# Will this change to a Trainium2 kernel pass its check?

The kernel runs 3 model parts in a row (whispe, codegen350, persimmon) on the 8 cores of one Trainium2 chip. It is written with Tile and Bass and kept as a source tree under src/, which a build step joins into one file. The check builds it, runs it in the instruction-level simulator with the race detector on, and compares the outputs with a reference. The source before the change passes.

## The change

~~~diff
--- a/src/codegen350/norm_in.py
+++ b/src/codegen350/norm_in.py
@@ -5,7 +5,7 @@
     x, box = y0[:, :, b * C.BLOCK : (b + 1) * C.BLOCK], env.exchange.inbox
     sums = env.arena.bank(bank, [P, 2, C.BLOCK], F32, "c_ln")
     send = lambda _: env.exchange.gather(box.h[b][:].rearrange("p r k i -> p r (k i)"), st.h_own[:, b, :, :].rearrange("p k i -> p (k i)"))
-    yield from norm_columns(env, pool, sums, {0: st.h_own[:, b, :, :]}, x, x, C.EPS, send)
+    yield from norm_columns(env, pool, sums, {0: st.h_own[:, b, :, :]}, x, C.EPS, send)
     bias = st.cols.col("b_down").unsqueeze(2).broadcast_to([P, C.KT, C.BLOCK])
     env.nc.gpsimd.tensor_tensor(st.resid[:, b, :, :], x, bias, op=ALU.add)
 
--- a/src/common/consts.py
+++ b/src/common/consts.py
@@ -1,6 +1,6 @@
 from concourse.masks import make_causal_mask, make_identity
 from src.common.env import ALU, BF16, F32, P
-MASKED = -1e30
+MASKED = -(2.0**100)
 class Consts:
     def __init__(self, env, pool):
         nc, self.pool = env.nc, pool
@@ -10,6 +10,8 @@
         make_causal_mask(nc, self.mask[:], mask_val=MASKED)
         self.ones = pool.tile([P, P], BF16, name="ones")
         nc.vector.memset(self.ones[:], 1.0)
+        self.ones_f32 = pool.tile([P, P], F32, name="ones_f32")
+        nc.vector.memset(self.ones_f32[:], 1.0)
         self.zeros = pool.tile([P, 512], BF16, name="zeros")
         nc.vector.memset(self.zeros[:], 0.0)
         self.spare, self.one = (pool.tile([P, 1], F32, name=n) for n in ("spare", "one"))
--- a/src/common/norms.py
+++ b/src/common/norms.py
@@ -13,14 +13,15 @@
         env.nc.scalar.activation(out, turned, ACT.Identity, bias=bias, scale=gain)
     else:
         env.nc.vector.tensor_scalar(out, turned, gain, bias, op0=ALU.mult, op1=ALU.add)
-def norm_columns(env, pool, sums, outs, x, x_bf16, eps, sent, then=ACT.Gelu_apprx_tanh):
+def norm_columns(env, pool, sums, outs, x, eps, sent, then=ACT.Gelu_apprx_tanh):
     nc = env.nc
     _, tiles, n = x.shape
     dim = tiles * P
     wide = [P, tiles, n]
     env.consts.table(env, ACT.Sqrt)
+    ones = env.consts.ones_f32 if x.dtype == F32 else env.consts.ones
     for t in range(tiles):
-        nc.tensor.matmul(sums[:, 0, :], env.consts.ones[:], x_bf16[:, t, :], start=t == 0, stop=t == tiles - 1)
+        nc.tensor.matmul(sums[:, 0, :], ones[:], x[:, t, :], start=t == 0, stop=t == tiles - 1)
     yield
     c = pool.tile(wide, F32, name="lc_c", bufs=1)
     nc.vector.scalar_tensor_tensor(c[:], sums[:, 0, :].unsqueeze(1).broadcast_to(wide), -1.0 / dim, x, op0=ALU.mult, op1=ALU.add)
--- a/src/persimmon/norm_in.py
+++ b/src/persimmon/norm_in.py
@@ -4,5 +4,5 @@
 def norm_in(env, st, pool, y1, bank):
     sums = env.arena.bank(bank, [P, 2, C.BLOCK], F32, "p_ln")
     send = lambda _: env.exchange.gather(env.exchange.inbox.h[2][:].rearrange("p r k i -> p r (k i)"), st.xn_own[:].rearrange("p k i -> p (k i)"))
-    yield from norm_columns(env, pool, sums, {0: st.xn_own[:]}, y1, y1, C.EPS, send)
+    yield from norm_columns(env, pool, sums, {0: st.xn_own[:]}, y1, C.EPS, send)
 
--- a/src/whispe/merge.py
+++ b/src/whispe/merge.py
@@ -1,4 +1,4 @@
-from src.common.env import ACT, ALU, BF16, F32, P
+from src.common.env import ACT, ALU, F32, P
 from src.common.norms import norm_columns
 from src.whispe import config as C
 def merge(env, st, pool, g):
@@ -14,9 +14,7 @@
     for ct in range(C.KT):
         for r in range(C.KT):
             nc.tensor.matmul(y[:, ct, :], st.w_o[:, r, ct * P : (ct + 1) * P], box.mix[g][:, r, :], start=False, stop=r == C.KT - 1, skip_group_check=True)
-    near = pool.tile([P, C.KT, last - first], BF16, name="x1_near", bufs=1)
-    nc.vector.tensor_copy(near[:], y[:])
-    nc.scalar.copy(st.x1[:, :, own], y[:])
+    nc.vector.tensor_copy(st.x1[:, :, own], y[:])
     sums = env.arena.bank(5, [P, 2, last - first], F32, "w_ln")
     blocks = {f - first: f // C.BLOCK for f in range(first, last, C.BLOCK)}
     outs = {f: st.h2_own[b][:] for f, b in reversed(blocks.items())}
@@ -24,6 +22,6 @@
         b = blocks[f]
         env.exchange.gather(box.h[b][:].rearrange("p r k i -> p r (k i)"), st.h2_own[b][:].rearrange("p k i -> p (k i)"))
     bias = st.cols.col("b_down").unsqueeze(2).broadcast_to([P, C.KT, last - first])
-    yield from norm_columns(env, pool, sums, outs, st.x1[:, :, own], near[:], C.EPS, sent, ACT.Gelu_apprx_tanh if g else ACT.Exp)
+    yield from norm_columns(env, pool, sums, outs, st.x1[:, :, own], C.EPS, sent, ACT.Gelu_apprx_tanh if g else ACT.Exp)
     nc.gpsimd.tensor_tensor(st.x1[:, :, own], st.x1[:, :, own], bias, op=ALU.add)
 
~~~

## Review

The change adds a [P, P] F32 tile of ones, alters MASKED, removes the x_bf16 argument and drops the near tile in merge. Which files and lines of src/ name norm_columns, MASKED, ones or near?

~~~text
$ grep -rnE 'norm_columns|MASKED|consts\.ones|\bnear\b|x1_near|lc_c|ones_f32' src
src/common/consts.py:3:MASKED = -1e30
src/common/consts.py:10:        make_causal_mask(nc, self.mask[:], mask_val=MASKED)
src/common/vectors.py:36:        ones = self.env.consts.ones[at : at + 1, : ps.shape[1]]
src/common/vectors.py:40:        self.env.nc.tensor.matmul(ps, self.env.consts.ones[at : at + 1, :], self.tile[at : at + 1, :n], start=False, stop=stop, skip_group_check=True)
src/common/norms.py:16:def norm_columns(env, pool, sums, outs, x, x_bf16, eps, sent, then=ACT.Gelu_apprx_tanh):
src/common/norms.py:23:        nc.tensor.matmul(sums[:, 0, :], env.consts.ones[:], x_bf16[:, t, :], start=t == 0, stop=t == tiles - 1)
src/common/norms.py:25:    c = pool.tile(wide, F32, name="lc_c", bufs=1)
src/common/norms.py:30:        nc.tensor.matmul(sums[:, 1, :], env.consts.ones[:], sq[:, t, :], start=t == 0, stop=t == tiles - 1)
src/whispe/merge.py:2:from src.common.norms import norm_columns
src/whispe/merge.py:17:    near = pool.tile([P, C.KT, last - first], BF16, name="x1_near", bufs=1)
src/whispe/merge.py:18:    nc.vector.tensor_copy(near[:], y[:])
src/whispe/merge.py:27:    yield from norm_columns(env, pool, sums, outs, st.x1[:, :, own], near[:], C.EPS, sent, ACT.Gelu_apprx_tanh if g else ACT.Exp)
src/persimmon/norm_in.py:2:from src.common.norms import norm_columns
src/persimmon/norm_in.py:7:    yield from norm_columns(env, pool, sums, {0: st.xn_own[:]}, y1, y1, C.EPS, send)
src/codegen350/norm_in.py:2:from src.common.norms import norm_columns
src/codegen350/norm_in.py:8:    yield from norm_columns(env, pool, sums, {0: st.h_own[:, b, :, :]}, x, x, C.EPS, send)
~~~

Which engine writes st.x1 and the near tile, and where does the y bank come from, in src/whispe/merge.py?

~~~text
$ cat -n src/whispe/merge.py | sed -n '1,40p'
1	from src.common.env import ACT, ALU, BF16, F32, P
2	from src.common.norms import norm_columns
3	from src.whispe import config as C
4	def merge(env, st, pool, g):
5	    nc, box = env.nc, env.exchange.inbox
6	    first, last = C.GROUPS[g]
7	    own = slice(first, last)
8	    y = env.arena.bank(7, [P, C.KT, last - first], F32, "w_y")
9	    for ct in range(C.KT):
10	        nc.tensor.matmul(y[:, ct, :], st.own[:, ct * P : (ct + 1) * P], env.consts.ident[: C.OWN, own], start=ct == 0, stop=False, skip_group_check=True)
11	    for ct in range(C.KT):
12	        env.bias.onto_features("w.b_o", y[:, ct, :], ct, False)
13	    yield
14	    for ct in range(C.KT):
15	        for r in range(C.KT):
16	            nc.tensor.matmul(y[:, ct, :], st.w_o[:, r, ct * P : (ct + 1) * P], box.mix[g][:, r, :], start=False, stop=r == C.KT - 1, skip_group_check=True)
17	    near = pool.tile([P, C.KT, last - first], BF16, name="x1_near", bufs=1)
18	    nc.vector.tensor_copy(near[:], y[:])
19	    nc.scalar.copy(st.x1[:, :, own], y[:])
20	    sums = env.arena.bank(5, [P, 2, last - first], F32, "w_ln")
21	    blocks = {f - first: f // C.BLOCK for f in range(first, last, C.BLOCK)}
22	    outs = {f: st.h2_own[b][:] for f, b in reversed(blocks.items())}
23	    def sent(f):
24	        b = blocks[f]
25	        env.exchange.gather(box.h[b][:].rearrange("p r k i -> p r (k i)"), st.h2_own[b][:].rearrange("p k i -> p (k i)"))
26	    bias = st.cols.col("b_down").unsqueeze(2).broadcast_to([P, C.KT, last - first])
27	    yield from norm_columns(env, pool, sums, outs, st.x1[:, :, own], near[:], C.EPS, sent, ACT.Gelu_apprx_tanh if g else ACT.Exp)
28	    nc.gpsimd.tensor_tensor(st.x1[:, :, own], st.x1[:, :, own], bias, op=ALU.add)
~~~

The output shows norm_columns in three callers, and merge reading y on vector and scalar. Hazards opened: SBUF capacity or shifted offsets from ones_f32, mask values, F32 operand rules of matmul, vector and gpsimd order on st.x1. Which lines of src/ open pools, name banks or place tiles at fixed addresses?

~~~text
$ grep -rnE 'tile_pool|alloc|arena\.|\.bank\(|offset|def bank' src
src/main.py:16:        const = stack.enter_context(tc.tile_pool(name="const", bufs=1))
src/main.py:17:        pool = stack.enter_context(tc.tile_pool(name="scratch", bufs=2))
src/common/arena.py:30:        self.sbuf = stack.enter_context(env.tc.tile_pool(name="arena", bufs=1))
src/common/arena.py:38:        return self.sbuf.tile(list(shape), dtype, name=name.replace(".", "_"), offset=at)
src/common/arena.py:39:    def bank(self, first, shape, dtype, name):
src/common/arena.py:40:        return self.psum.tile(list(shape), dtype, name=name, tag=f"bank{first}_{name}", offset=first * BANK)
src/common/arena.py:49:        return self.arena.bank(first, shape, dtype, self.name)
src/common/arena.py:55:        return self.arena.place(self.names[(self.n - 1) % len(self.names)], shape, dtype)
src/common/stream.py:7:        self.ring = [env.tc.alloc_semaphore(f"stream{i}") for i in range(RING)]
src/common/stream.py:16:        return self.env.arena.place(name, [P, k // P, n], BF16)
src/common/hot.py:5:        self.banks = [env.arena.bank(b, [P, 512], F32, f"hot_{name}") for b in banks]
src/common/hot.py:7:        self.filled = env.tc.alloc_semaphore(f"{name}_filled")
src/common/hot.py:8:        self.freed = [env.tc.alloc_semaphore(f"{name}_freed{n}") for n in range(len(self.kinds))]
src/common/hot.py:40:        self.passed = env.tc.alloc_semaphore(f"{name}_passed")
src/common/consts.py:20:        ps = env.arena.bank(bank, [P, 512], F32, "warm") if n else None
src/common/consts.py:26:        ps = env.arena.bank(bank, [P, ap.shape[1]], F32, "probe")
src/common/softmax.py:6:        out.append(env.arena.place(f"{layer}.q{h}", [P, tokens], BF16))
src/whispe/order.py:75:        for _ in down(env, w, b, env.arena.part(1 - b)):
src/whispe/order.py:87:    drain(norm[0], p_fold, down(env, w, 2, env.arena.part(0)))
src/whispe/merge.py:8:    y = env.arena.bank(7, [P, C.KT, last - first], F32, "w_y")
src/whispe/merge.py:20:    sums = env.arena.bank(5, [P, 2, last - first], F32, "w_ln")
src/whispe/plan.py:17:    st.hid = [env.arena.place(f"w.hid{b}", [P, C.HT, C.SPAN], BF16) for b in range(C.BLOCKS)]
src/whispe/finish.py:6:    ps = env.arena.bank(bank, [P, C.KT, C.BLOCK], F32, "w_sum")
src/whispe/finish.py:11:    ps = env.arena.bank(bank, [C.OWN, C.DIM], BF16, "w_rows")
src/whispe/finish.py:14:    rows = env.arena.place("w.rows", [C.OWN, C.DIM], BF16)
src/whispe/attention.py:15:            banks[qt] = a.bank(6, [P, P], F32, "w_m")
src/whispe/prepare.py:10:    st.cols = turn_rows(env, const, env.arena.bank(7, [P, 128], BF16, "cols"), st.rows, st.spans, "w")
src/whispe/prepare.py:14:    ps = env.arena.bank(7, [P, C.HT], F32, "fold")
src/persimmon/down.py:6:    part = env.arena.place(f"part{tt}{half}", [P, RANKS, C.HALF_COLS], BF16)
src/persimmon/norm_in.py:5:    sums = env.arena.bank(bank, [P, 2, C.BLOCK], F32, "p_ln")
src/persimmon/up.py:6:    pos = [env.arena.place(f"p.pos{i}", [P, C.TOKENS], F32) for i in range(2)]
src/persimmon/finish.py:8:        self.ps = env.arena.bank(bank, [P, C.COLS], F32, "p_sum")
src/persimmon/prepare.py:6:    st.cols = turn_rows(env, const, env.arena.bank(3, [P, 128], BF16, "cols"), st.rows, st.spans, "p")
src/persimmon/prepare.py:8:    ps = env.arena.bank(3, [P, C.HT], F32, "fold")
src/build.py:89:            self.edits.append((n.lineno, n.col_offset, n.end_col_offset, new))
src/build.py:95:                self.edit(n.lineno, n.col_offset, n.id, new)
src/build.py:103:                        self.edits.append((a.lineno, a.col_offset, a.end_col_offset, f"{a.name} as {self.prefix}{short}"))
src/build.py:105:                        self.edits.append((a.lineno, a.col_offset, a.end_col_offset, f"{a.name}, {short} as {self.prefix}{short}"))
src/build.py:108:            self.edits.append((n.lineno, n.col_offset, n.end_col_offset, "global " + ", ".join(self.prefix + x for x in n.names)))
src/build.py:112:            self.edit(n.lineno, line.index(n.name.encode(), line.index(b"class " if isinstance(n, ast.ClassDef) else b"def ", n.col_offset) + 4), n.name, self.prefix + n.name)
(53 lines in all)
~~~

The dtype of the norm input decides which ones tile is chosen. Which lines of src/ name x1, y1, y0 or the mask?

~~~text
$ grep -rnE '\bx1\b|\by1\b|\by0\b|\.mask\b' src
src/common/arena.py:21:              *[(f"c.p{i}", 1024) for i in range(2)], *[(f"c.pt{i}", 1024) for i in range(2)], ("c.y1", 1024))
src/common/arena.py:25:_BACK = _row(_end(_FRONT), ("w.mix0", 1024), ("w.mix1", 512), ("w.x1", 3072), *[(f"w.h2_own{b}", 512) for b in BLOCKS], ("w.y0", 1536), ("w.own", 2048))
src/common/inbox.py:9:        self.y0 = nc.dram_tensor("y0_all", [768, 1024], BF16)
src/common/inbox.py:10:        self.y1 = nc.dram_tensor("y1_all", [512, 1024], BF16)
src/common/inbox.py:12:        return [*self.mix, *self.h, *self.parts, self.cols, self.y0, self.y1]
src/common/consts.py:9:        self.mask = pool.tile([P, P], BF16, name="causal")
src/common/consts.py:10:        make_causal_mask(nc, self.mask[:], mask_val=MASKED)
src/common/softmax.py:26:            nc.tensor.matmul(u.s[:, u.keys - P :], c.ident[:], c.mask[:], start=False, stop=True, skip_group_check=True)
src/whispe/order.py:82:    norm = {b: c_norm.norm_in(env, c, pool, w.y0, b, (4, 7)[b]) for b in (1, 0)}
src/whispe/merge.py:19:    nc.scalar.copy(st.x1[:, :, own], y[:])
src/whispe/merge.py:27:    yield from norm_columns(env, pool, sums, outs, st.x1[:, :, own], near[:], C.EPS, sent, ACT.Gelu_apprx_tanh if g else ACT.Exp)
src/whispe/merge.py:28:    nc.gpsimd.tensor_tensor(st.x1[:, :, own], st.x1[:, :, own], bias, op=ALU.add)
src/whispe/plan.py:13:    st.x1 = a.place("w.x1", [P, C.KT, C.OWN], F32)
src/whispe/plan.py:15:    st.y0 = a.place("w.y0", [P, C.KT, C.OWN], BF16)
src/whispe/finish.py:8:    env.nc.vector.tensor_tensor(st.y0[:, :, own], ps[:], st.x1[:, :, own], op=ALU.add)
src/whispe/finish.py:10:    nc, y0 = env.nc, env.exchange.inbox.y0
src/whispe/finish.py:13:        nc.tensor.transpose(ps[:, kt * P : (kt + 1) * P], st.y0[:, kt, :], env.consts.ident[:])
src/whispe/finish.py:16:    by_core = y0[:, :].rearrange("(b r i) n -> r b i n", r=RANKS, i=C.BLOCK)
src/whispe/finish.py:17:    env.exchange.to_zero((y0[:, :], lambda r: by_core[r], rows[:], lambda: nc.sync.dma_start(env.outs[0][:, :], y0[:, :])))
src/persimmon/norm_in.py:4:def norm_in(env, st, pool, y1, bank):
src/persimmon/norm_in.py:7:    yield from norm_columns(env, pool, sums, {0: st.xn_own[:]}, y1, y1, C.EPS, send)
src/persimmon/residual.py:2:def send_residual(env, st, y1):
src/persimmon/residual.py:4:        env.nc.gpsimd.tensor_copy(st.twice[:, half, :, :], y1)
src/codegen350/norm_in.py:4:def norm_in(env, st, pool, y0, b, bank):
src/codegen350/norm_in.py:5:    x, box = y0[:, :, b * C.BLOCK : (b + 1) * C.BLOCK], env.exchange.inbox
src/codegen350/order.py:34:    y1 = c.y1[:, :, 32:64]
src/codegen350/order.py:35:    norm = p_norm.norm_in(env, p, pool, y1, 3)
src/codegen350/order.py:41:    send_residual(env, p, y1)
src/codegen350/plan.py:14:    st.y1 = a.place("c.y1", [P, C.KT, C.OWN], BF16)
src/codegen350/finish.py:7:    env.nc.vector.tensor_tensor(st.y1[:, :, b * C.BLOCK : (b + 1) * C.BLOCK], ps[:], st.resid[:, b, :, :], op=ALU.add)
src/codegen350/finish.py:9:    nc, y1 = env.nc, env.exchange.inbox.y1
src/codegen350/finish.py:12:        nc.tensor.transpose(ps[:, kt * P : (kt + 1) * P], st.y1[:, kt, :], env.consts.ident[:])
src/codegen350/finish.py:15:    by_core = y1[:, :].rearrange("(b r i) n -> r b i n", r=RANKS, i=C.BLOCK)
src/codegen350/finish.py:16:    env.exchange.to_zero((y1[:, :], lambda r: by_core[r], rows[:], lambda: nc.sync.dma_start(env.outs[1][:, :], y1[:, :])))
~~~

The grep showed pools const and scratch opened in src/main.py. In what order are they and the arena opened?

~~~text
$ cat -n src/main.py | sed -n '1,19p'
1	from contextlib import ExitStack
2	from src.codegen350 import config as codegen_config
3	from src.common.arena import Arena
4	from src.common.consts import Consts
5	from src.common.env import Env
6	from src.persimmon import config as persimmon_config
7	from src.schedule import run
8	from src.whispe import config as whispe_config
9	def input_shard_spec():
10	    return {**whispe_config.SHARDS, **codegen_config.SHARDS, **persimmon_config.SHARDS}
11	def tile_stack_whispe_codegen350_persimmon_kernel(tc, ins, outs):
12	    env = Env(tc, ins, outs)
13	    env.rank = env.nc.partition_id()
14	    with ExitStack() as stack:
15	        env.arena = Arena(env, stack)
16	        const = stack.enter_context(tc.tile_pool(name="const", bufs=1))
17	        pool = stack.enter_context(tc.tile_pool(name="scratch", bufs=2))
18	        env.consts = Consts(env, const)
19	        run(env, stack, const, pool)
~~~

The mask is read in softmax.py line 26 by a matmul with c.ident. What is done with the masked scores there, and can the changed MASKED turn into an overflow?

~~~text
$ cat -n src/common/softmax.py | sed -n '1,80p'
1	from src.common.env import ACT, ALU, AXIS, BF16, F32, P
2	CHUNK = 512
3	def place_queries(env, layer, tokens):
4	    out = []
5	    for h in range(2):
6	        out.append(env.arena.place(f"{layer}.q{h}", [P, tokens], BF16))
7	        env.nc.gpsimd.memset(out[h][(1 - h) * P // 2 : (2 - h) * P // 2, :], 0.0)
8	    return out
9	class Unit:
10	    def __init__(self, q, k, v, head, head_dim, qt, keys, causal, out, urgent=False):
11	        self.q, self.k, self.v, self.qt, self.keys, self.causal, self.out, self.urgent = q, k, v, qt, keys, causal, out, urgent
12	        self.e = slice(head * head_dim, (head + 1) * head_dim)
13	        self.tiles = keys // P
14	class Pipeline:
15	    def __init__(self, env, pool, scores, turns, spare, p, pt):
16	        self.env, self.pool, self.spare = env, pool, spare
17	        self.scores, self.turns, self.p, self.pt, self.n, self.due = scores, turns, p, pt, 0, []
18	    def score(self, u):
19	        nc, c = self.env.nc, self.env.consts
20	        u.s = self.scores.take([P, u.keys], F32)
21	        for a in range(0, u.keys, CHUNK):
22	            z = min(u.keys, a + CHUNK)
23	            last = u.causal and z == u.keys
24	            nc.tensor.matmul(u.s[:, a:z], u.q[:, u.qt * P : (u.qt + 1) * P], u.k[:, a:z], start=True, stop=not last, skip_group_check=u.causal)
25	        if u.causal:
26	            nc.tensor.matmul(u.s[:, u.keys - P :], c.ident[:], c.mask[:], start=False, stop=True, skip_group_check=True)
27	    def exp(self, u):
28	        nc = self.env.nc
29	        low, total, inv = (self.pool.tile([P, 1], F32, name=f"sm_{n}", bufs=3) for n in ("low", "sum", "inv"))
30	        nc.vector.reduce_max(low[:], u.s[:], axis=AXIS.X, negate=True)
31	        u.p = self.p.take([P, u.keys], BF16)
32	        nc.scalar.activation(u.p[:], u.s[:], ACT.Exp, bias=low[:], accum_out=total[:])
33	        u.total, u.inv = total, inv
34	    def divide(self, u):
35	        nc = self.env.nc
36	        nc.vector.reciprocal(u.inv[:], u.total[:])
37	        nc.gpsimd.tensor_scalar(u.p[:], u.p[:], u.inv[:], 1.0, op0=ALU.mult, op1=ALU.mult)
38	    def turn(self, u):
39	        nc = self.env.nc
40	        turned = self.turns.take([P, u.tiles, P], BF16)
41	        for rt in range(u.tiles):
42	            nc.tensor.transpose(turned[:, rt, :], u.p[:, rt * P : (rt + 1) * P], self.env.consts.ident[:])
43	        u.pt = self.pt.take([P, u.tiles, P], BF16)
44	        self.n += 1
45	        if self.n % 2:
46	            nc.scalar.copy(u.pt[:], turned[:])
47	        else:
48	            self.due.append((u.pt, turned))
49	    def copy_due(self):
50	        for out, src in self.due:
51	            self.env.nc.vector.tensor_copy(out[:], src[:])
52	        self.due = []
53	    def mix(self, u):
54	        for rt in range(u.tiles):
55	            self.env.nc.tensor.matmul(u.out()[u.e, :], u.v[:, rt, u.e], u.pt[:, rt, :], start=rt == 0, stop=rt == u.tiles - 1)
56	    def run(self, units, after, warm=None):
57	        n, late = len(units), []
58	        for i in range(-2, n + 2):
59	            if i + 2 < n:
60	                self.score(units[i + 2])
61	            if i < 1:
62	                self._warm(warm, i)
63	            if 0 <= i + 1 < n:
64	                self.exp(units[i + 1])
65	            self.copy_due()
66	            if 0 <= i < n:
67	                self.divide(units[i])
68	            for u in late:
69	                after(u)
70	            late = []
71	            if 0 <= i - 1 < n:
72	                self.turn(units[i - 1])
73	            if 0 <= i - 2:
74	                self.mix(units[i - 2])
75	                late = [units[i - 2]]
76	            if late and (late[0].urgent or i == n + 1):
77	                after(late.pop())
78	            if i > 0:
79	                self._warm(warm, i)
80	            yield i
~~~

The grep showed two or more raw semaphores in hot.py. Which instructions increment and which wait on them, and does a matmul or vector count from merge take part?

~~~text
$ cat -n src/common/hot.py | sed -n '1,48p'
1	from src.common.env import F32, P
2	class Hot:
3	    def __init__(self, env, name, banks, engines):
4	        self.env, self.name, self.engines = env, name, engines
5	        self.banks = [env.arena.bank(b, [P, 512], F32, f"hot_{name}") for b in banks]
6	        self.kinds = list(dict.fromkeys(engines))
7	        self.filled = env.tc.alloc_semaphore(f"{name}_filled")
8	        self.freed = [env.tc.alloc_semaphore(f"{name}_freed{n}") for n in range(len(self.kinds))]
9	    def _freed(self, n):
10	        who = self.engines[n % len(self.engines)]
11	        value = sum(self.engines[k % len(self.engines)] is who for k in range(n + 1))
12	        return self.freed[self.kinds.index(who)], value
13	    def run(self, jobs, read, written, second=None):
14	        nc, done = self.env.nc, {}
15	        with self.env.tc.tile_critical(name=f"hot_{self.name}", done=done):
16	            for n, (matmuls, evacuate) in enumerate(jobs):
17	                if n >= len(self.banks):
18	                    nc.tensor.wait_ge(*self._freed(n - len(self.banks)))
19	                ps = self.banks[n % len(self.banks)][:, : _columns(matmuls[0][1])]
20	                for k, (lhs, rhs) in enumerate(matmuls):
21	                    mm = nc.tensor.matmul(ps, lhs, rhs, start=k == 0, stop=k == len(matmuls) - 1)
22	                mm.then_inc(self.filled, 1)
23	                engine = self.engines[n % len(self.engines)]
24	                engine.wait_ge(self.filled, n + 1)
25	                if second and n >= 2:
26	                    engine.wait_ge(second.passed, n - 1)
27	                sem, value = self._freed(n)
28	                evacuate(engine, ps).then_inc(sem, 1)
29	                if second:
30	                    second.engine.wait_ge(sem, value)
31	                    second.work(n).then_inc(second.passed, 1)
32	            done[(self.filled, len(jobs))] = list(read)
33	            for sem, value in {self._freed(n)[0]: self._freed(n)[1] for n in range(len(jobs))}.items():
34	                done[(sem, value)] = [*written, *self.banks]
35	            if second:
36	                done[(second.passed, len(jobs))] = [*written, *second.written]
37	class Second:
38	    def __init__(self, env, name, engine, work, written):
39	        self.engine, self.work, self.written = engine, work, written
40	        self.passed = env.tc.alloc_semaphore(f"{name}_passed")
41	def hidden_jobs(w, src, tiles, evacuate):
42	    one = lambda t: [(w[:, kt, t * P : (t + 1) * P], src(kt)) for kt in range(w.shape[1])]
43	    return [(one(t), lambda engine, ps, t=t: evacuate(t, engine, ps)) for t in range(tiles)]
44	def _columns(ap):
45	    n = 1
46	    for d in ap.shape[1:]:
47	        n *= d
48	    return n
~~~

The changed matmul takes F32 operands from SBUF when merge calls it. Which lines of lib/ hold a rule about F32 on the tensor engine?

~~~text
$ grep -rnE '(fp32|float32).{0,60}(lhsT|rhs|moving|stationary|weights|ldweights|LoadStationary|four passes|4 passes)|PE.{0,20}(fp32|float32)' lib/concourse
(library or docs, not printed)
~~~

How does src/schedule.py run the three layers, and does it fix the engine order by a manual schedule?

~~~text
$ cat -n src/schedule.py | sed -n '1,25p'
1	from src.codegen350 import load as c_load
2	from src.codegen350 import order as c_order
3	from src.common.vectors import BiasRows
4	from src.common.exchange import Exchange
5	from src.common.stream import Stream
6	from src.persimmon import load as p_load
7	from src.persimmon import order as p_order
8	from src.whispe import load as w_load
9	from src.whispe import order as w_order
10	from src.whispe import plan as w_plan
11	TRANSFERS = 32
12	def run(env, stack, const, pool):
13	    env.stream, env.bias = Stream(env), BiasRows(env, const, 1024)
14	    w, c, p = w_load.load(env, const), c_load.load_small(env, const), p_load.load_small(env, const)
15	    c_load.load(env, c)
16	    env.exchange = Exchange(env, stack, TRANSFERS)
17	    w_plan.place(env, w)
18	    with env.tc.manual_schedule():
19	        env.consts.warm(env, 26)
20	        att = w_order.front(env, const, pool, w)
21	        w_plan.place_hidden(env, w)
22	        w_order.attend(env, const, pool, w, c, p, att)
23	        w_order.mlp(env, const, pool, w, c, p)
24	        rest = c_order.both_blocks(env, const, pool, w, c, p)
25	        p_order.tail(env, c, p, rest)
~~~

schedule.py runs lines 19 to 25 under manual_schedule (line 18). The capacity and shapes of merge rest on C.GROUPS, C.KT and C.OWN. What values does src/whispe/config.py give them?

~~~text
$ cat -n src/whispe/config.py | sed -n '1,17p'
1	ALL = ("core_a", "core_b", "hbm")
2	TOKENS, DIM, HEADS, HEAD_DIM, HIDDEN = 768, 1024, 16, 64, 4096
3	EPS, SCALE = 1e-5, 0.125
4	HEADS_HERE = 2
5	BLOCK, BLOCKS = 32, 3
6	SPAN = 256
7	OWN = BLOCK * BLOCKS
8	GROUPS = ((0, 64), (64, 96))
9	KT = DIM // 128
10	HT = HIDDEN // 8 // 128
11	TT = TOKENS // 128
12	HALF = TOKENS // 2
13	SHARDS = {
14	    "whispe_w_q": (None, ALL), "whispe_w_k": (None, ALL), "whispe_w_v": (None, ALL),
15	    "whispe_b_q": (ALL,), "whispe_b_k": (ALL,), "whispe_b_v": (ALL,),
16	    "whispe_w_up": (None, ALL), "whispe_b_up": (ALL,), "whispe_w_down": (ALL, None),
17	}
~~~

config.py gives C.KT = 8 and widths 64 and 32. Near is 8 * 64 * 2 = 1024 bytes against 128 * 4 = 512 for ones_f32. The grep in lib/ pointed to numerics/pe.py lines 93 and 101 for F32 contractions. Who uses the F32 contraction, and is equality of a dtype defined in the stubs?

~~~text
$ grep -rnE 'contract_fp32\b|class dt\b|class Dtype|matmul.*dtype|dtype.*matmul|ones_f32|\.dtype == (mybir\.dt\.float32|F32|FP32)' lib/concourse
(library or docs, not printed)
~~~

The dtype grep pointed to numerics/pe.py lines 30 and 93 and showed that dt is an Enum in dt.py line 18, so equality holds for the same member. What does pe.py say of F32 operands?

~~~text
$ cat -n lib/concourse/numerics/pe.py | sed -n '15,64p'
(library or docs, not printed)
~~~

The change leaves the yields in place. pe.py describes F32 operands as split into halves. The SBUF limit was not read, yet the pools shrink in sum. Does the changed kernel build, run and match the reference?

## Verdict

1. The change sums F32 x1 with ones_f32 instead of the BF16 near tile, copies y to x1 on vector instead of scalar, and alters MASKED.
2. Memory: near took 8 * 64 * 2 = 1024 bytes of scratch (config.py lines 8 and 9, merge.py line 17); ones_f32 takes 128 * 4 = 512 in const. The sum shrinks by 512. The arena is opened first (main.py lines 15 to 17), so its offsets stay. The usable SBUF limit was not read.
3. Order: vector now reads bank 7 and writes x1; the tensor engine then reads x1, and gpsimd overwrites it at merge.py line 28. x1 and the bank come from the arena, and Tile likely orders these accesses. The gpsimd write likely gains a wait on the tensor read. That rule in the scheduler was not opened.
4. Deadlock: under manual_schedule (schedule.py line 18) the vector copy stands where the near copy stood, before the matmuls of the sum. The yields are unmoved, and the raw counts of hot.py lines 18 to 31 belong to its own jobs.
5. Types: w.x1 is F32 (plan.py line 13); y0 and y1 are BF16, so both operands match. pe.py lines 26 to 30 describe F32 products by halves; the mean becomes more exact.
6. MASKED is added by a BF16 identity matmul (softmax.py line 26), stays finite near -1.27e30, and its exponential is zero.
7. The risk that weighs most is capacity, and it falls. The kernel likely passes.

Forecast: passes.

## The check

~~~text
tile_stack_whispe_codegen350_persimmon.py: 50 modules, 1352 lines
Relative error of output 0 in the simulator: 3.472e-03
Relative error of output 1 in the simulator: 5.086e-03
Relative error of output 2 in the simulator: 5.972e-03
1 passed
~~~

## What the pass rests on

The check passed, with relative errors 3.472e-03, 5.086e-03 and 5.972e-03. The new choice in norms.py pairs F32 with F32 and BF16 with BF16. Do the docs say that a matmul with one F32 and one BF16 operand is rejected?

~~~text
$ grep -rnE '(both|mix|match|same|must).{0,60}(fp32|FP32|float32)|(fp32|FP32|float32).{0,60}(both|mixed|must match|other operand)' docs/trainium-docs
(library or docs, not printed)
~~~

The lines found in docs/ did not say whether mixed operands are rejected, so the rule stays unread. Without the choice of ones by dtype, merge pairs BF16 ones with F32 x1, while the two norm_in callers stay BF16. Does the build refuse that matmul?

The choice of ones by x.dtype in norm_columns of src/common/norms.py keeps both operands of the sum's matmul in one format. With env.consts.ones taken for every x, merge hands the tensor engine BF16 ones as stationary operand and the F32 tile w.x1 as moving operand. The matmul builder likely rejects a pair of one F32 and one BF16 operand, so the build should stop in merge with an error on the dtypes, before any core runs.

~~~diff
--- a/src/common/norms.py
+++ b/src/common/norms.py
@@ -19,7 +19,7 @@
     dim = tiles * P
     wide = [P, tiles, n]
     env.consts.table(env, ACT.Sqrt)
-    ones = env.consts.ones_f32 if x.dtype == F32 else env.consts.ones
+    ones = env.consts.ones
     for t in range(tiles):
         nc.tensor.matmul(sums[:, 0, :], ones[:], x[:, t, :], start=t == 0, stop=t == tiles - 1)
     yield
~~~

The build likely stops at the first matmul of the sum in norm_columns, called from merge for group 0, with an assertion that F32 and BF16 operands do not mix.

~~~text
tile_stack_whispe_codegen350_persimmon.py: 50 modules, 1352 lines
src/main.py:19: in tile_stack_whispe_codegen350_persimmon_kernel
src/schedule.py:22: in schedule__run
src/whispe/order.py:61: in whispe_order__attend
src/common/order.py:11: in common_order__drain
src/whispe/merge.py:25: in whispe_merge__merge
src/common/norms.py:24: in common_norms__norm_columns
E   AssertionError: matmul: lhsT has dtype dt.bfloat16 and rhs dt.float32; when either input is float32 or float32r both must have the same dtype (the compiler back end fails NEFF generation with NCC_IBIR034 "Mixing of 32-bit and non-32-bit Matmult inputs not supported"); tensor_copy one operand into a tile of the other's dtype
1 failed
~~~

## Why

In norm_columns of src/common/norms.py the change takes ones_f32 when x is F32 and the BF16 ones otherwise. Merge passes a slice of w.x1, an F32 tile, while the norm_in of codegen350 and of persimmon get slices of the BF16 tiles w.y0 and c.y1, so both operands of the first sum's matmul share a dtype in all three callers. The changed kernel passed. With env.consts.ones taken for every x, the build stopped at that matmul, called from merge, with an AssertionError naming bfloat16 against float32. The runs do not isolate the order of accesses to w.x1, the SBUF space or the new MASKED value.

In these runs the first sum's matmul held where the ones and the summed operand had one dtype, and failed at the build where BF16 ones met an F32 operand.

Read before the verdict: src/whispe/merge.py:1-40, src/main.py:1-19, src/common/softmax.py:1-80, src/common/hot.py:1-48, src/schedule.py:1-25, src/whispe/config.py:1-17, lib/concourse/numerics/pe.py:15-64.
